# Will this change to a Trainium2 kernel pass its check?

The kernel runs 3 model parts in a row (gemma1b, dsv2, olmo1) on the 8 cores of one Trainium2 chip. It is written with Tile and Bass and kept as a source tree under src/, which a build step joins into one file. The check builds it, runs it in the instruction-level simulator with the race detector on, and compares the outputs with a reference. The source before the change passes.

## The change

~~~diff
--- a/src/olmo1/inputs.py
+++ b/src/olmo1/inputs.py
@@ -3,9 +3,8 @@
 def load_keys(k, chunk, after):
     h, b = divmod(CHUNK * chunk, 48)
     k.m["keys", chunk] = k.stream.load(k.sb["o_keys"][:, chunk % PLACES], k.ins["olmo1_k_past"][b : b + CHUNK, h, :, :].rearrange("b s e -> s b e"), after)
-def load_projection(k, i, k0, k1, after):
-    out, name = k.sb["o_w"][:, k0:k1, 256 * i : 256 * i + 256], "qkv"[i]
-    k.m.setdefault(("o_w", i), []).append(k.stream.load(out, tiles(k.ins[f"olmo1_w_{name}"], k0, k1), after))
+def load_projection(k, i, after):
+    k.m["o_w", i] = k.stream.load(k.sb["o_w"][:, i], tiles(k.ins[f"olmo1_w_{'qkv'[i]}"], 0, 16), after)
 def load_values(k, part, after):
     h, b = divmod(CHUNK * part, 48)
     out = k.sb["o_v0"][:, CHUNK * part : CHUNK * part + CHUNK, :] if part < 4 else k.sb[f"o_v{part - 3}"][:]
--- a/src/olmo1/plan.py
+++ b/src/olmo1/plan.py
@@ -1,7 +1,7 @@
 from src.common.kit import BF, F32
 def place(k):
     row = k.sb.row
-    row("B", 0, ("o_kT", [128, 96, 128], BF), ("o_w", [128, 16, 768], BF))
+    row("B", 0, ("o_kT", [128, 96, 128], BF), ("o_w", [128, 3, 16, 256], BF))
     row("C", 0, ("o_keys", [128, 4, 16, 128], BF))
     at = row("C", 0, ("o_v0", [128, 64, 128], BF), ("y1T", [128, 8, 2, 48], BF), ("o_c", [128, 16, 48], BF), ("o_sq", [128, 16, 48], BF),
              ("o_mix", [128, 8, 2, 48], BF))
--- a/src/olmo1/project.py
+++ b/src/olmo1/project.py
@@ -25,7 +25,7 @@
     k.pe.wait(k.m["o_cg"], k.m["o_w", i], k.banks.free[bank] if i == 0 else None)
     for part in (2 * i, 2 * i + 1):
         for j in range(16):
-            k.m["o_qkv"] = mm(k, out[:, part, :], k.sb["o_w"][:, j, 128 * part : 128 * part + 128], k.sb["o_cg"][:, j, :], j == 0, j == 15, mark=j == 15)
+            k.m["o_qkv"] = mm(k, out[:, part, :], k.sb["o_w"][:, i, j, 128 * (part % 2) : 128 * (part % 2) + 128], k.sb["o_cg"][:, j, :], j == 0, j == 15, mark=j == 15)
 def token_scales(k, bank):
     sb = k.sb
     scale = sb.tiny("o_scale", [128, 48], F32)
--- a/src/phases/dsv2.py
+++ b/src/phases/dsv2.py
@@ -20,18 +20,13 @@
 def stream_for_mlp(k, part):
     up = lambda name, k0, after: inputs.load_up(k, name, k0, k0 + 4, after)
     if part == 0:
-        up("gate", 0, [k.m["y", 0].ready, k.m["x1", 2], k.m["y_attn", 1]])
-        inputs.load_tiles(k, "w_o", 0, 16, k.m["y", 1].ready)
-        up("gate", 4, k.m["yr", 0].ready)
+        up("gate", 4, k.m["y", 1].ready)
     elif part == 1:
-        up("gate", 8, k.m["yr", 1].ready)
-        for name, k0 in (("gate", 12), ("up", 0)):
-            up(name, k0, k.m["kvT", 0].ready)
-    elif part == 2:
-        for k0 in (4, 8):
-            up("up", k0, k.m["kvT", 1].ready)
+        up("gate", 8, k.m["kvT", 0])
+        up("gate", 12, k.m["d_mix", 0])
     else:
-        up("up", 12, k.m["d_mix", 0].ready)
+        for k0 in (0, 4, 8, 12):
+            up("up", k0, k.m["xg", 0].ready)
         inputs.load_down(k, range(2), ())
 def first_half(k):
     project.latents(k, 0, 4)
@@ -73,9 +68,8 @@
     stream_for_mlp(k, 0)
     first_half(k)
     stream_for_mlp(k, 1)
+    second_half(k)
     stream_for_mlp(k, 2)
-    stream_for_mlp(k, 3)
-    second_half(k)
     finish.rows(k, 1, (2, 3))
     o_project.prepare(k)
     mlp.zero_rows(k)
--- a/src/phases/last.py
+++ b/src/phases/last.py
@@ -8,7 +8,7 @@
 from src.phases.keys import turn_keys
 from src.phases.mlp import UP
 def stream_for_olmo1(k):
-    d_inputs.load_down(k, range(2, 6), k.m["xg", 0].ready)
+    d_inputs.load_down(k, range(2, 6), ())
     k.m["kT free"] = k.m["up done", 2]
     for chunk, after in ((0, [k.m["d_mix", 1].ready, k.m["query", 1, 1]]), (1, ()), (2, [k.m["kn", 1, 1], k.m["d_v", 1]])):
         inputs.load_keys(k, chunk, after)
@@ -31,8 +31,7 @@
     down(0, 0, 1, 2, 3, banks=(5, 6, 7, 5))
     out.send(k, 1, 4)
     for i in range(3):
-        for k0 in (0, 8):
-            inputs.load_projection(k, i, k0, k0 + 8, k.m["down 1", 2])
+        inputs.load_projection(k, i, k.m["down 1", 2])
     up(1, 0)
     turn_keys(k, (4, 5), 0, 1)
     inputs.load_keys(k, 4, k.m["keys read", 0])
@@ -45,6 +44,7 @@
     project.send(k)
     turn_keys(k, (4, 5), 4, 5)
     inputs.load_values(k, 2, k.m["keys read", 2])
+    finish.rows(k, 2, (0, 1))
     out.start_scales(k, 1)
     up(1, 4)
     up(1, 5)
@@ -67,7 +67,6 @@
     turn_keys(k, (6, 7), 10, 11)
     inputs.load_values(k, 1, k.m["keys read", 5])
     inputs.load_wo(k, k.m["y1b", 0, 1])
-    finish.rows(k, 2, (0, 1))
     inputs.load_values(k, 4, k.m["rows", "y0_2"].read)
     inputs.load_values(k, 5, k.m["d_y", 1, 1].read)
     project.rotate(k, 4, 5)
--- a/src/phases/mlp.py
+++ b/src/phases/mlp.py
@@ -10,6 +10,9 @@
     inputs.load_down(k, 0, 3)
     inputs.load_down(k, 3, 7)
     d_inputs.load_tiles(k, "w_q", 0, 16, [k.m["head scale", "q", 1], k.m["xo"]])
+def stream_ahead(k):
+    d_inputs.load_tiles(k, "w_o", 0, 16)
+    d_inputs.load_up(k, "gate", 0, 4, [k.m["x1", 2], k.m["y_attn", 1]])
 def gemma1b_down(k, g, banks=(0, 1, 2)):
     for c in range(3):
         mlp.down_part(k, g, c, banks[c], c == 1)
@@ -38,6 +41,7 @@
         mlp.up_tile(k, g, j, UP[j % 2])
         for step in beside_up(k, n):
             step()
+    stream_ahead(k)
     act_tables.use(k, "exp")
     d_inputs.pad(k, [k.m["x1", 2], k.m["y_attn", 1]])
     for n, bank in enumerate((4, 5, 6, 7, 4, 5)):
~~~

## Review

The diff moves the loads of w_o and of the first gate quarter into a new stream_ahead in src/phases/mlp.py, and the load of w_o loses its wait on y 1. Which steps of src/phases/mlp.py stand before and after that place?

~~~text
$ cat -n src/phases/mlp.py | sed -n '1,75p'
1	from src.common import act_tables
2	from src.dsv2 import fold
3	from src.dsv2 import inputs as d_inputs
4	from src.gemma1b import attend, finish, inputs, mlp, out
5	UP = ((0, 2), (1, 3))
6	def stream_for_dsv2(k):
7	    inputs.load_up(k, "w_up", 1, 0, 9, k.m["hT", 0])
8	    d_inputs.load_kv(k)
9	    d_inputs.load_tiles(k, "w_lift", 0, 4)
10	    inputs.load_down(k, 0, 3)
11	    inputs.load_down(k, 3, 7)
12	    d_inputs.load_tiles(k, "w_q", 0, 16, [k.m["head scale", "q", 1], k.m["xo"]])
13	def gemma1b_down(k, g, banks=(0, 1, 2)):
14	    for c in range(3):
15	        mlp.down_part(k, g, c, banks[c], c == 1)
16	def beside_up(k, n):
17	    return {
18	        0: [lambda: attend.turn_probs(k, 1, 4), lambda: attend.mix(k, 1, 5)],
19	        1: [lambda: out.partial(k, 1, ((6, 0, 5, False), (7, 5, 4, True)))],
20	        2: [lambda: fold.turn_tables(k, 4)],
21	        9: [lambda: out.late_residual(k, 0, 4, 5)],
22	        11: [lambda: out.late_residual(k, 1, 4, 5)],
23	        12: [lambda: out.late_residual(k, 2, 4, 5)],
24	        13: [lambda: out.late_residual(k, 3, 4, 5)],
25	    }.get(n, []) + {
26	        7: [lambda: fold.fold_tile(k, "wkv", 0), lambda: fold.fold_tile(k, "wkv", 1)],
27	        8: [lambda: fold.fold_tile(k, "wkv", 2), lambda: fold.fold_tile(k, "wkv", 3)],
28	        9: [lambda: fold.fold_tile(k, "wkv", 4), lambda: fold.fold_lift(k, 0)],
29	        10: [lambda: fold.fold_tile(k, "wkv", 5), lambda: fold.fold_lift(k, 1)],
30	        11: [lambda: fold.fold_tile(k, "wkv", 6), lambda: fold.fold_lift(k, 2)],
31	        12: [lambda: fold.fold_tile(k, "wkv", 7), lambda: fold.fold_lift(k, 3)],
32	        13: [lambda: fold.fold_tile(k, "wkv", 8)],
33	    }.get(n, [])
34	def late(k, j):
35	    mlp.late_tile(k, 2, j, UP[j % 2])
36	def gemma1b_mlp(k):
37	    for n, (g, j) in enumerate([(g, j) for js in (range(4), range(4, 7)) for g in (0, 1) for j in js]):
38	        mlp.up_tile(k, g, j, UP[j % 2])
39	        for step in beside_up(k, n):
40	            step()
41	    act_tables.use(k, "exp")
42	    d_inputs.pad(k, [k.m["x1", 2], k.m["y_attn", 1]])
43	    for n, bank in enumerate((4, 5, 6, 7, 4, 5)):
44	        mlp.down_part(k, n // 3, n % 3, bank, n % 3 == 1)
45	        if n > 2:
46	            fold.fold_tile(k, "wq", n - 3)
47	    d_inputs.zero_down(k)
48	    late(k, 0)
49	    finish.start(k, 0, 7)
50	    fold.fold_tile(k, "wq", 3)
51	    finish.end(k, 0, 4)
52	    late(k, 1)
53	    finish.send(k, 0, 5)
54	    fold.fold_tile(k, "wq", 4)
55	    late(k, 2)
56	    finish.start(k, 1, 6)
57	    fold.fold_tile(k, "wq", 5)
58	    finish.end(k, 1, 7)
59	    fold.fold_tile(k, "wq", 6)
60	    late(k, 3)
61	    finish.send(k, 1, 4)
62	    for j in (7, 8):
63	        fold.fold_tile(k, "wq", j)
~~~

By the diff stream_ahead stands between lines 40 and 41, after the up tiles and before the pad and the down parts; these lines do not spell out where x1 2 and y_attn 1 are set. From d_inputs.load_tiles and load_up in the diff: which SBUF tiles do they write, and what wait is the default?

~~~text
$ cat -n src/dsv2/inputs.py | sed -n '1,60p'
1	import concourse.bass as bass
2	from src.common.consts import Batch
3	from src.common.kit import BF
4	from src.common.stream import tiles
5	from src.dsv2.config import FF, HIDDEN, PAD
6	def load_small(k):
7	    batch = Batch(k, k.pool, "dsv2_small")
8	    for name in ("cos", "sin"):
9	        batch.load(k.sb.tiny(f"d_{name}", [128, 2, 32], BF)[:], k.ins[f"dsv2_{name}"].rearrange("(i p) c -> p i c", p=128))
10	    k.m["dsv2_small"] = batch.mark()
11	def load_kv(k, after=()):
12	    kv, raw = tiles(k.ins["dsv2_w_kv"], 0, 16), k.sb["d_wkv_raw"]
13	    k.m["d_wkv_raw"] = [k.stream.load(raw[:, :, 0:128], kv[:, :, bass.ds((k.sp_pid // 2) * 128, 128)], after),
14	                        k.stream.load(raw[:, :, 128:192], kv[:, :, 512:576])]
15	def load_tiles(k, name, k0, k1, after=()):
16	    out = {"w_q": "d_wq_raw", "w_lift": "d_lift", "w_o": "d_wo"}[name]
17	    k.m.setdefault(("loaded", out), []).append(k.stream.load(k.sb[out][:, k0:k1, :], tiles(k.ins[f"dsv2_{name}"], k0, k1), after))
18	def load_up(k, name, k0, k1, after):
19	    out = k.sb[f"d_{name}"][:, FF * k0 : FF * k1].rearrange("p (k c) -> p k c", c=FF)
20	    k.m.setdefault(f"d_{name}", []).append(k.stream.load(out, tiles(k.ins[f"dsv2_w_{name}"], k0, k1), after))
21	def pad(k, after):
22	    k.pool.wait(after)
23	    for name in ("d_gate", "d_up"):
24	        k.m["d_pad"] = k.pool.done(k.nc.gpsimd.memset(k.sb[name][:, 16 * FF : 16 * FF + PAD], 0.0))
25	def zero_down(k):
26	    for rows in (slice(32, 64), slice(64, 128)):
27	        k.pool.wait(k.pool.last)
28	        k.m["d_down zeros"] = k.pool.done(k.nc.gpsimd.memset(k.sb["d_down"][rows, 5, :], 0.0))
29	def load_down(k, hidden, after):
30	    for j in hidden:
31	        rows = 128 if j < 5 else HIDDEN[5][1]
32	        src = k.ins["dsv2_w_down"][128 * j : 128 * j + rows, :]
33	        k.m.setdefault("d_down", []).append(k.stream.load(k.sb["d_down"][0:rows, j, :], src, [after, k.m["folded"], k.m["d_down zeros"]]))
~~~

The diff gives load_tiles for w_o no wait and gives o_w a new shape in its row; the earlier lines do not show where tiles lie. From row in the diff's plan hunk: which rows and offsets do the plans place, and which tiles share bytes with w_o and gate?

~~~text
$ grep -rnE 'row\(|at = |\[128, .*(BF|F32)\]\)' src
src/olmo1/plan.py:4:    row("B", 0, ("o_kT", [128, 96, 128], BF), ("o_w", [128, 16, 768], BF))
src/olmo1/plan.py:5:    row("C", 0, ("o_keys", [128, 4, 16, 128], BF))
src/olmo1/plan.py:6:    at = row("C", 0, ("o_v0", [128, 64, 128], BF), ("y1T", [128, 8, 2, 48], BF), ("o_c", [128, 16, 48], BF), ("o_sq", [128, 16, 48], BF),
src/olmo1/plan.py:9:    row("D", 36864, ("o_v1", [128, 16, 128], BF))
src/olmo1/plan.py:10:    at = row("D", 46272, ("o_v2", [128, 16, 128], BF), ("o_wo", [128, 16, 256], BF))
src/olmo1/plan.py:12:    at = row("D", 40960, ("o_e", [96, 128], F32), ("o_p", [96, 128], BF), ("o_pT", [128, 96], BF), ("o_qk", [128, 4, 48], BF),
src/olmo1/plan.py:15:    row("D", 25600, ("o_cg", [128, 16, 48], BF))
src/olmo1/plan.py:16:    row("D", 31232, ("o_s", [128, 96], F32))
src/gemma1b/inputs.py:20:def _by_row(k, name):
src/gemma1b/inputs.py:24:    batch.load(*_by_row(k, "w_k"))
src/gemma1b/inputs.py:27:    k.m[name] = k.stream.load(*_by_row(k, name), after)
src/gemma1b/plan.py:6:    row("A", 0, ("x_tok", [128, 3, 1152], BF), ("xT", [128, 9, 384], BF), ("w_k", [128, 9, 256], BF), ("w_v", [128, 9, 256], BF),
src/gemma1b/plan.py:9:    row("B", 0, ("w_gate", [128, KT * FF + PAD], BF), ("w_up", [128, KT * FF + PAD], BF), ("w_down", [128, 7, 1152], BF))
src/gemma1b/plan.py:10:    row("C", 22656, ("junk", [128, 3, 1152], BF), ("x48", [48, 1152], BF))
src/gemma1b/plan.py:11:    at = row("D", 0, ("mask", [128, 2, 384], BF), ("cos", [128, 3, 128], BF), ("sin", [128, 3, 128], BF), ("head_gains", [1, 512], BF),
src/gemma1b/plan.py:16:    at = row("D", at, ("mixT", [128, 2, 192], BF), ("cos_q", [128, 2, 128], BF), ("sin_q", [128, 2, 128], BF))
src/gemma1b/plan.py:18:    at = row("D", 32768, ("xo", [128, KT, OWN], BF), ("x1", [128, KT, OWN], F32), ("nsq", [128, KT, OWN], BF), ("yg", [128, KT, OWN], F32))
src/gemma1b/plan.py:20:        at = row("D", at, (f"h_src{g}", [128, KT, EACH], BF), (f"yr_src{g}", [128, KT + 2, EACH], BF))
src/gemma1b/plan.py:21:    at = row("D", at, ("y0_tok", [16, 1152], BF))
src/gemma1b/plan.py:24:        row("D", BLOCK * g + 4096, (f"y_src{g}", [128, 8, KT, EACH], BF), (f"y_dst{g}", [128, 8, KT, EACH], BF))
src/gemma1b/plan.py:25:    row("D", BLOCK * 2, ("hT2", [128, 8, KT, EACH], BF), ("hid2", [128, 7, 128], BF), ("gate2", [128, 7, 128], BF))
src/gemma1b/plan.py:26:    at = row("D", 43712, *((f"hT{g}", [128, 8, KT, EACH], BF) for g in (0, 1)), *((f"hid{g}", [128, 7, 128], BF) for g in (0, 1)),
src/gemma1b/qkv.py:31:    n, at = _rows(what, i), i + 3 * (what == "q")
src/gemma1b/out.py:22:    flat = lambda name: sb[f"{name}{a}"][:].rearrange("p s m t -> p s (m t)")
src/common/arena.py:7:        self.nc, self.tensors, self.tiny_at = nc, {}, ZONES["CONST"][0]
src/common/arena.py:8:        self.at = {}
src/common/arena.py:24:        at, self.tiny_at = self.tiny_at, self.tiny_at + (size + 31) // 32 * 32
src/common/arena.py:27:    def row(self, zone, at, *items):
src/common/consts.py:11:        base, at = c // width * width, c % width
src/common/consts.py:60:    batch, at = Batch(k, k.pool, "consts2"), 0
src/common/consts.py:67:    batch, at = k.gains_batch
src/common/consts.py:74:    raw, at = k.sb["gains_raw"], 0
src/dsv2/rows.py:8:    at = slice(128 * first, 128 * (first + count))
src/dsv2/plan.py:5:    row("C", 0, ("d_wq", [128, 9, 384], BF), ("d_wkv", [128, 9, 192], BF), ("d_lift", [128, 4, 512], BF), ("d_wo", [128, 16, 256], BF),
src/dsv2/plan.py:7:    at = row("C", 24704, ("d_wq_raw", [128, 16, 384], BF), ("d_wkv_raw", [128, 16, 192], BF))
src/dsv2/plan.py:9:    row("A", 0, ("d_gate", [128, 16 * FF + PAD], BF), ("d_up", [128, 16 * FF + PAD], BF))
src/dsv2/plan.py:10:    at = row("D", 43712, *((f"yr{h}", [128, 8, 11, 16], BF) for h in (0, 1)),
src/dsv2/plan.py:13:    at = row("D", at, ("qn", [128, 2, 256], BF), ("q_raw", [128, 256], BF), ("q_rot", [128, 256], BF), ("d_t1", [128, 128], F32),
src/dsv2/plan.py:17:    row("D", 56768, ("fold2", [128, 384], F32))
src/dsv2/plan.py:18:    row("D", 60096, ("x2", [128, 2, 256], F32))
(51 lines in all)
~~~

The grep lists row placements: src/dsv2/plan.py line 5 puts d_wo in C at 14464, after 6912, 3456 and 4096 bytes, and line 9 puts d_gate at A 0, where src/gemma1b/plan.py line 6 has x_tok and others. What are the full gemma1b items in A, B, C and D?

~~~text
$ cat -n src/gemma1b/plan.py | sed -n '1,34p'
1	from src.common.kit import BF, F32
2	from src.gemma1b.config import EACH, FF, GROUPS, KT, OWN, PAD
3	BLOCK = 8704
4	def place(k):
5	    row = k.sb.row
6	    row("A", 0, ("x_tok", [128, 3, 1152], BF), ("xT", [128, 9, 384], BF), ("w_k", [128, 9, 256], BF), ("w_v", [128, 9, 256], BF),
7	        ("w_q", [128, 9, 256], BF), ("w_o", [128, 2, 1152], BF),
8	        *((f"w_{way}{a}", [128, 8, 9, 16 - 8 * a], BF) for way in ("src", "dst") for a in (0, 1)))
9	    row("B", 0, ("w_gate", [128, KT * FF + PAD], BF), ("w_up", [128, KT * FF + PAD], BF), ("w_down", [128, 7, 1152], BF))
10	    row("C", 22656, ("junk", [128, 3, 1152], BF), ("x48", [48, 1152], BF))
11	    at = row("D", 0, ("mask", [128, 2, 384], BF), ("cos", [128, 3, 128], BF), ("sin", [128, 3, 128], BF), ("head_gains", [1, 512], BF),
12	             ("ck", [128, 3, 256], F32), ("sk", [128, 3, 256], F32), ("cq", [128, 2, 256], F32), ("sq", [128, 2, 256], F32),
13	             ("kT", [128, 2, 384], BF), ("qT", [128, 2, 192], BF), ("v", [128, 3, 256], BF), ("t1", [128, 2, 256], F32),
14	             ("t2", [128, 2, 256], F32), ("kr", [128, 2, 256], BF), ("prob", [128, 2, 384], F32), ("probn", [128, 2, 384], BF),
15	             ("probT", [128, 3, 192], BF))
16	    at = row("D", at, ("mixT", [128, 2, 192], BF), ("cos_q", [128, 2, 128], BF), ("sin_q", [128, 2, 128], BF))
17	    assert at <= 32768
18	    at = row("D", 32768, ("xo", [128, KT, OWN], BF), ("x1", [128, KT, OWN], F32), ("nsq", [128, KT, OWN], BF), ("yg", [128, KT, OWN], F32))
19	    for g in range(GROUPS):
20	        at = row("D", at, (f"h_src{g}", [128, KT, EACH], BF), (f"yr_src{g}", [128, KT + 2, EACH], BF))
21	    at = row("D", at, ("y0_tok", [16, 1152], BF))
22	    assert at <= 43712
23	    for g in range(GROUPS):
24	        row("D", BLOCK * g + 4096, (f"y_src{g}", [128, 8, KT, EACH], BF), (f"y_dst{g}", [128, 8, KT, EACH], BF))
25	    row("D", BLOCK * 2, ("hT2", [128, 8, KT, EACH], BF), ("hid2", [128, 7, 128], BF), ("gate2", [128, 7, 128], BF))
26	    at = row("D", 43712, *((f"hT{g}", [128, 8, KT, EACH], BF) for g in (0, 1)), *((f"hid{g}", [128, 7, 128], BF) for g in (0, 1)),
27	             ("act1", [128, 2, 128], BF))
28	    assert at <= 58304
~~~

src/gemma1b/plan.py line 6 puts x_tok at A 0 (6912 bytes), then xT, w_k and more under d_gate; line 10 starts C at 22656, where d_wo ends (14464 plus 8192). From the hunk in src/phases/dsv2.py: in which order do loads, halves and finish.rows stand?

~~~text
$ cat -n src/phases/dsv2.py | sed -n '1,80p'
1	from src.common import act_tables
2	from src.dsv2 import attend, inputs, lift, mlp, out, project
3	from src.gemma1b import finish
4	from src.gemma1b import mlp as g_mlp
5	from src.olmo1 import project as o_project
6	from src.phases.mlp import gemma1b_down, late
7	def queries(k, g, banks):
8	    for part, bank in zip((2, 0, 1), banks):
9	        project.query_tile(k, g, part, bank)
10	    project.rotate_queries(k, g, banks[0])
11	def lift_half(k, g, banks):
12	    a, b, c, d = banks
13	    lift.latent_squares(k, g)
14	    lift.keys(k, g, 0, a)
15	    lift.keys(k, g, 1, b)
16	    lift.latent_scales(k, g, c)
17	    lift.values(k, g, d)
18	    lift.scale_keys(k, g, 0, a)
19	    lift.scale_keys(k, g, 1, b)
20	def stream_for_mlp(k, part):
21	    up = lambda name, k0, after: inputs.load_up(k, name, k0, k0 + 4, after)
22	    if part == 0:
23	        up("gate", 0, [k.m["y", 0].ready, k.m["x1", 2], k.m["y_attn", 1]])
24	        inputs.load_tiles(k, "w_o", 0, 16, k.m["y", 1].ready)
25	        up("gate", 4, k.m["yr", 0].ready)
26	    elif part == 1:
27	        up("gate", 8, k.m["yr", 1].ready)
28	        for name, k0 in (("gate", 12), ("up", 0)):
29	            up(name, k0, k.m["kvT", 0].ready)
30	    elif part == 2:
31	        for k0 in (4, 8):
32	            up("up", k0, k.m["kvT", 1].ready)
33	    else:
34	        up("up", 12, k.m["d_mix", 0].ready)
35	        inputs.load_down(k, range(2), ())
36	def first_half(k):
37	    project.latents(k, 0, 4)
38	    for j in (4, 5, 6):
39	        late(k, j)
40	    act_tables.use(k, "gelu")
41	    g_mlp.late_act(k, 2)
42	    act_tables.use(k, "exp")
43	    project.rotate_keys(k, 0, 5)
44	    queries(k, 0, (5, 6, 7))
45	    lift_half(k, 0, (4, 5, 2, 3))
46	    project.latents(k, 1, 0)
47	    attend.scores(k, 0, 0, 6)
48	    attend.scores(k, 0, 1, 7)
49	    attend.softmax(k, 0, (6, 7))
50	    project.rotate_keys(k, 1, 1)
51	    queries(k, 1, (5, 0, 1))
52	    attend.turn_probs(k, 0, 0, 2)
53	    attend.turn_probs(k, 0, 1, 3)
54	    attend.mix(k, 0, 0, 6)
55	    attend.mix(k, 0, 1, 7)
56	def second_half(k):
57	    gemma1b_down(k, 2)
58	    lift_half(k, 1, (4, 5, 0, 1))
59	    out.w_o(k, 0, 3)
60	    out.residual(k, 0, 3)
61	    attend.scores(k, 1, 0, 4)
62	    attend.scores(k, 1, 1, 5)
63	    out.send(k, 0, 2)
64	    attend.softmax(k, 1, (4, 5))
65	    finish.rows(k, 0, (0, 1))
66	    finish.start(k, 2, 6)
67	    finish.end(k, 2, 7)
68	    attend.turn_probs(k, 1, 0, 2)
69	    attend.turn_probs(k, 1, 1, 3)
70	    attend.mix(k, 1, 0, 0)
71	    attend.mix(k, 1, 1, 1)
72	def dsv2_attention(k):
73	    stream_for_mlp(k, 0)
74	    first_half(k)
75	    stream_for_mlp(k, 1)
76	    stream_for_mlp(k, 2)
77	    stream_for_mlp(k, 3)
78	    second_half(k)
79	    finish.rows(k, 1, (2, 3))
80	    o_project.prepare(k)
~~~

Lines 63 and 65 run out.send and finish.rows inside second_half, which the change puts before the late loads of up; lines 70 to 71 mix half 1; who sets xg 0 is not shown. From finish.rows in the hunks of src/phases/last.py and src/phases/dsv2.py: what does it read, write and wait on, and where is yr set?

~~~text
$ cat -n src/gemma1b/finish.py | sed -n '1,62p'
1	from src.common.kit import ALU, F32, I32
2	from src.common.norms import squares, token_scale
3	from src.common.ops import act_copy, tt, turn
4	from src.gemma1b.config import EACH, KT
5	from src.gemma1b.mlp import total
6	from src.gemma1b.out import norm_end, norm_room, norm_start, own
7	def start(k, g, bank):
8	    y, ready = total(k, g, bank)
9	    k.banks.free[bank] = norm_start(k, g, y, ready, k.g["g_m2"])
10	def y0_of(k, g):
11	    return k.sb[f"yr_src{g}"][:, 0:9, :]
12	def end(k, g, bank):
13	    sb, y = k.sb, y0_of(k, g)
14	    a = norm_end(k, g, bank)
15	    k.dve.wait(a)
16	    sq, yg = norm_room(k, g)
17	    k.m["y0b", g] = tt(k.dve, y, yg, sb["x1"][:, :, own(g)], ALU.add)
18	    if g < 2:
19	        k.m["y0 sq", g] = squares(k, y, k.m["y0b", g], sq)
20	def send(k, g, bank):
21	    sb, src = k.sb, k.sb[f"yr_src{g}"]
22	    ones = [sb["twos"][:] if kt < 7 else sb["ones"][:] for kt in range(KT)]
23	    ready = [k.m["y0 sq", g], k.m["twos"]]
24	    scale = src.bitcast(F32)[:].rearrange("p a b -> p (a b)")[:, 72:88]
25	    a = token_scale(k, norm_room(k, g)[0], ready, scale, 2048, bank, ones)
26	    k.m["yr", g] = k.exchange.gather(sb[f"yr{g}"].bitcast(I32)[:].rearrange("p r a b -> p r (a b)"), src.bitcast(I32)[:].rearrange("p a b -> p (a b)"),
27	                                      "R p f -> S p R f", after=[a, k.m["y0b", g]])
28	def rows(k, g, banks):
29	    sb, done, before = k.sb, [], k.m.get("y0 read")
30	    k.pe.wait(k.m["y0b", g])
31	    for b, k0, k1 in ((banks[0], 0, 5), (banks[1], 5, 9)):
32	        k.pe.wait(k.banks.free[b])
33	        for kt in range(k0, k1):
34	            t = turn(k, k.banks.turn(b, EACH, 128, 128 * (kt - k0)), y0_of(k, g)[:, kt, :], k.c["ident"], mark=kt == k1 - 1)
35	        k.act.wait(t, before)
36	        e = k.banks.free[b] = act_copy(k, sb["y0_tok"][:, 128 * k0 : 128 * k1], k.banks.turn(b, EACH, 128 * (k1 - k0)))
37	        done.append(e)
38	    k.m["rows", f"y0_{g}"] = k.exchange.gather(k.rows[f"y0_{g}"][:, :, :], sb["y0_tok"][:], "R p f -> S R p f", after=done)
39	    k.m["y0 read"] = k.m["rows", f"y0_{g}"].read
~~~

Line 38 sends y0_tok to k.rows by exchange.gather and lines 30 to 35 wait on y0b, the bank and y0 read; yr is set in line 26, the setter of y is not shown. The possible hazards are shared bytes of d_wo or gate, banks 0 and 1, stream and exchange counts, and wait types. Where does Stream sit, and where does it wait?

~~~text
$ grep -rnE 'class |def |sem|% |Mark|\.ready' src/common/stream.py
1:from src.common.lanes import Mark
2:def tiles(dram, k0, k1, p=128):
4:class Stream:
5:    def __init__(self, k, depth=16):
7:        self.ring = [k.tc.alloc_semaphore(f"stream{i}") for i in range(depth)]
8:    def load(self, out, in_, after=()):
14:            sp.wait(Mark(self.ring[slot], 16 * turn))
16:        return Mark(self.ring[slot], 16 * (turn + 1))
~~~

Lines 7 to 16 show a ring of 16 semaphores and, in line 14, a wait on the slot's earlier turn, so fewer o_w loads shift the slots of later loads. From the waits in the diff: where are xg, kvT, d_mix, y, x1, y_attn, o_w and the loaded marks set or read, and who touches x_tok and y0_tok?

~~~text
$ grep -rnE 'm\["(xg|kvT|d_mix|y|x1|y_attn|o_w|yr)"|"loaded"|"(d_wo|o_w|x_tok|gains_raw)"\]|row\("C"|"y0_tok"\]|m\["(d_gate|d_pad)"\]' src
src/olmo1/inputs.py:7:    out, name = k.sb["o_w"][:, k0:k1, 256 * i : 256 * i + 256], "qkv"[i]
src/olmo1/project.py:25:    k.pe.wait(k.m["o_cg"], k.m["o_w", i], k.banks.free[bank] if i == 0 else None)
src/olmo1/project.py:28:            k.m["o_qkv"] = mm(k, out[:, part, :], k.sb["o_w"][:, j, 128 * part : 128 * part + 128], k.sb["o_cg"][:, j, :], j == 0, j == 15, mark=j == 15)
src/olmo1/plan.py:5:    row("C", 0, ("o_keys", [128, 4, 16, 128], BF))
src/olmo1/plan.py:6:    at = row("C", 0, ("o_v0", [128, 64, 128], BF), ("y1T", [128, 8, 2, 48], BF), ("o_c", [128, 16, 48], BF), ("o_sq", [128, 16, 48], BF),
src/gemma1b/inputs.py:16:        batch.load(k.sb["x_tok"][:, i, :], x[:, i, :])
src/gemma1b/inputs.py:19:    k.m["x"].append(k.stream.load(k.sb["x_tok"][:, 2, :], k.ins["gemma1b_x"][256:384, :]))
src/gemma1b/mlp.py:55:        k.m["y", g] = k.exchange.scatter(sb[f"y_dst{g}"][:], sb[f"y_src{g}"][:], "R p S k t -> S p R k t", after=[k.m["y part", g, i] for i in range(3)])
src/gemma1b/mlp.py:58:    k.pe.wait(k.m["y", g], k.banks.free[bank])
src/gemma1b/turn_x.py:12:        t = turn(k, k.banks.turn(b, 128, 128, 128 * i), k.sb["x_tok"][:, i, bass.ds(kt, 128, step=KT)], k.c["ident"], mark=i == 1)
src/gemma1b/turn_x.py:24:        k.m["rest", n] = turn(k, k.banks.turn(bank, 128, 128, 128 * (kt - 4 * n)), k.sb["x_tok"][:, 2, bass.ds(kt, 128, step=KT)],
src/gemma1b/turn_x.py:40:    k.m["x_ssq", i] = activate(k, sb["junk"][:, i, :], sb["x_tok"][:, i, :], ACT.Square, accum=sb["x_ssq"][:, i : i + 1])
src/gemma1b/plan.py:10:    row("C", 22656, ("junk", [128, 3, 1152], BF), ("x48", [48, 1152], BF))
src/gemma1b/finish.py:26:    k.m["yr", g] = k.exchange.gather(sb[f"yr{g}"].bitcast(I32)[:].rearrange("p r a b -> p r (a b)"), src.bitcast(I32)[:].rearrange("p a b -> p (a b)"),
src/gemma1b/finish.py:36:        e = k.banks.free[b] = act_copy(k, sb["y0_tok"][:, 128 * k0 : 128 * k1], k.banks.turn(b, EACH, 128 * (k1 - k0)))
src/gemma1b/finish.py:38:    k.m["rows", f"y0_{g}"] = k.exchange.gather(k.rows[f"y0_{g}"][:, :, :], sb["y0_tok"][:], "R p f -> S R p f", after=done)
src/gemma1b/out.py:31:    k.m["y_attn", a] = t
src/gemma1b/out.py:53:    sq = [squares(k, y[:, i], k.m["y_attn", a], _natural(sb["nsq"][:, :, cols], count)[:, i]) for i in range(count)]
src/gemma1b/out.py:69:    b = k.m["x1", g] = tt(k.dve, sb["x1"][:, :, t], yg, sb["xo"][:, :, t], ALU.add)
src/gemma1b/out.py:74:    k.m["x1 sq", g] = squares(k, k.sb["x1"][:, :, own(g)], k.m["x1", g], norm_room(k, g)[0])
src/phases/last.py:11:    d_inputs.load_down(k, range(2, 6), k.m["xg", 0].ready)
src/phases/last.py:13:    for chunk, after in ((0, [k.m["d_mix", 1].ready, k.m["query", 1, 1]]), (1, ()), (2, [k.m["kn", 1, 1], k.m["d_v", 1]])):
src/phases/mlp.py:42:    d_inputs.pad(k, [k.m["x1", 2], k.m["y_attn", 1]])
src/phases/dsv2.py:23:        up("gate", 0, [k.m["y", 0].ready, k.m["x1", 2], k.m["y_attn", 1]])
src/phases/dsv2.py:24:        inputs.load_tiles(k, "w_o", 0, 16, k.m["y", 1].ready)
src/phases/dsv2.py:25:        up("gate", 4, k.m["yr", 0].ready)
src/phases/dsv2.py:27:        up("gate", 8, k.m["yr", 1].ready)
src/phases/dsv2.py:29:            up(name, k0, k.m["kvT", 0].ready)
src/phases/dsv2.py:32:            up("up", k0, k.m["kvT", 1].ready)
src/phases/dsv2.py:34:        up("up", 12, k.m["d_mix", 0].ready)
src/common/consts.py:68:    raw = k.sb["gains_raw"]
src/common/consts.py:74:    raw, at = k.sb["gains_raw"], 0
src/dsv2/inputs.py:17:    k.m.setdefault(("loaded", out), []).append(k.stream.load(k.sb[out][:, k0:k1, :], tiles(k.ins[f"dsv2_{name}"], k0, k1), after))
src/dsv2/inputs.py:24:        k.m["d_pad"] = k.pool.done(k.nc.gpsimd.memset(k.sb[name][:, 16 * FF : 16 * FF + PAD], 0.0))
src/dsv2/mlp.py:6:    k.pe.wait(k.m["d_pad"], k.m[w], k.m["xg", h], k.banks.free[bank])
src/dsv2/project.py:11:    k.pe.wait(k.m["yr", g], k.m["d_wkv"], k.banks.free[bank])
src/dsv2/project.py:16:    k.dve.wait(t, k.m["yr", g])
src/dsv2/project.py:19:    k.m["kvT", g] = k.exchange.gather(sb[f"kvT{g}"][:].rearrange("p (r t) -> p r t", r=8), sb[f"kv_src{g}"][:], "R p t -> S p R t", after=[e])
src/dsv2/project.py:26:    k.pe.wait(k.m["yr", g], k.m["d_wq"], k.banks.free[bank])
src/dsv2/project.py:30:    k.dve.wait(t, k.m["yr", g])
(54 lines in all)
~~~

The grep shows kvT as a gather (src/dsv2/project.py line 19) and yr gathers passed whole to pe.wait; it stops at 40 of 54 lines, so row C of src/dsv2/plan.py and the setter of d_mix are not shown. From line 5 of that plan: what lies around d_wo and d_gate?

~~~text
$ cat -n src/dsv2/plan.py | sed -n '1,30p'
1	from src.common.kit import BF, F32
2	from src.dsv2.config import FF, GROUPS, PAD
3	def place(k):
4	    row = k.sb.row
5	    row("C", 0, ("d_wq", [128, 9, 384], BF), ("d_wkv", [128, 9, 192], BF), ("d_lift", [128, 4, 512], BF), ("d_wo", [128, 16, 256], BF),
6	        ("d_down", [128, 6, 2048], BF))
7	    at = row("C", 24704, ("d_wq_raw", [128, 16, 384], BF), ("d_wkv_raw", [128, 16, 192], BF))
8	    assert at <= k.sb.at["d_down"] + 5 * 4096
9	    row("A", 0, ("d_gate", [128, 16 * FF + PAD], BF), ("d_up", [128, 16 * FF + PAD], BF))
10	    at = row("D", 43712, *((f"yr{h}", [128, 8, 11, 16], BF) for h in (0, 1)),
11	             *((f"kvT{h}", [128, 512], BF) for h in (0, 1)), *((f"kv_src{h}", [128, 64], BF) for h in (0, 1)),
12	             *((f"k_raw{h}", [128, 128], BF) for h in (0, 1)))
13	    at = row("D", at, ("qn", [128, 2, 256], BF), ("q_raw", [128, 256], BF), ("q_rot", [128, 256], BF), ("d_t1", [128, 128], F32),
14	        ("d_t2", [128, 128], F32), ("d_cosT", [128, 256], BF), ("d_sinT", [128, 256], BF), ("d_mix_src", [128, 2, 128], BF),
15	        ("k_rot", [128, 256], BF), ("kn", [128, 2, 256], BF), ("fold", [128, 384], F32))
16	    assert k.sb.at["fold"] == 58304 and at <= 60096
17	    row("D", 56768, ("fold2", [128, 384], F32))
18	    row("D", 60096, ("x2", [128, 2, 256], F32))
19	    row("D", 0, ("lat_sq0", [128, 4, 128], BF), ("lat_r0", [128, 128], F32), ("d_prob0", [128, 2, 128], F32), ("d_probn0", [128, 2, 128], BF),
20	        ("d_probT0", [128, 2, 128], BF), ("d_v", [128, 2, 256], BF), ("d_mix0", [128, 8, 2, 128], BF))
21	    row("D", 8704, ("lat_sq1", [128, 4, 128], BF), ("lat_r1", [128, 128], F32), ("d_probn1", [128, 2, 256], BF), ("d_probT1", [128, 2, 256], BF))
22	    row("D", 13312, ("d_mix1", [128, 8, 2, 128], BF))
23	    row("D", 17408, ("xg1", [128, 8, 258], BF), ("d_prob1", [128, 2, 256], F32))
24	    row("D", 27136, ("xg0", [128, 8, 258], BF), ("xg_src", [128, 2, 258], BF))
25	    row("D", 12288, ("x2_sq", [128, 2, 256], BF))
26	    row("D", 0, ("r2", [128, 256], F32), ("d_a", [128, 6, 128], BF))
27	    row("D", 3584, ("y1_tok", [128, 2, 256], BF), *((f"d_hid{g}", [128, 6, n], BF) for g, (_, n) in enumerate(GROUPS)), ("y1b", [128, 2, 256], BF))
28	    row("D", 8704, *((f"d_y_src{g}", [128, 8, 2, n], BF) for g, (_, n) in enumerate(GROUPS)))
29	    for g, place_ in enumerate((58560, 43712, 32768)):
30	        row("D", place_, (f"d_y_dst{g}", [128, 8, 2, GROUPS[g][1]], BF))
~~~

Line 5 sums to 22656 for the end of d_wo, d_down starts there, and d_wq_raw sits at 24704; line 9 gives d_gate and d_up. Banks 0 and 1 under the moved finish.rows, o_w, and the exchange engines are still open. From the last.py hunks: what stands around both places of finish.rows and the loads of o_w?

~~~text
$ cat -n src/phases/last.py | sed -n '10,82p'
10	def stream_for_olmo1(k):
11	    d_inputs.load_down(k, range(2, 6), k.m["xg", 0].ready)
12	    k.m["kT free"] = k.m["up done", 2]
13	    for chunk, after in ((0, [k.m["d_mix", 1].ready, k.m["query", 1, 1]]), (1, ()), (2, [k.m["kn", 1, 1], k.m["d_v", 1]])):
14	        inputs.load_keys(k, chunk, after)
15	def dsv2_mlp_and_olmo1(k):
16	    up = lambda g, j: mlp.up_tile(k, g, j, UP[j % 2])
17	    def down(g, *quads, banks=(0, 1, 2, 3)):
18	        for n in quads:
19	            mlp.down(k, g, n // 2, n % 2, banks[n], n % 2 == 1)
20	    act_tables.use(k, "silu")
21	    out.start_scales(k, 0)
22	    warm(k, 4, 5)
23	    out.end_scales(k, 0, 5)
24	    for j in range(6):
25	        up(0, j)
26	    mlp.silu(k, 0)
27	    out.w_o(k, 1, 4)
28	    inputs.load_keys(k, 3, k.m["d_out", 1])
29	    mlp.product(k, 0)
30	    out.residual(k, 1, 4)
31	    down(0, 0, 1, 2, 3, banks=(5, 6, 7, 5))
32	    out.send(k, 1, 4)
33	    for i in range(3):
34	        for k0 in (0, 8):
35	            inputs.load_projection(k, i, k0, k0 + 8, k.m["down 1", 2])
36	    up(1, 0)
37	    turn_keys(k, (4, 5), 0, 1)
38	    inputs.load_keys(k, 4, k.m["keys read", 0])
39	    up(1, 1)
40	    turn_keys(k, (4, 5), 2, 3)
41	    inputs.load_keys(k, 5, k.m["keys read", 1])
42	    up(1, 2)
43	    up(1, 3)
44	    mlp.finish(k, 0, 6)
45	    project.send(k)
46	    turn_keys(k, (4, 5), 4, 5)
47	    inputs.load_values(k, 2, k.m["keys read", 2])
48	    out.start_scales(k, 1)
49	    up(1, 4)
50	    up(1, 5)
51	    out.end_scales(k, 1, 4)
52	    mlp.silu(k, 1)
53	    mlp.product(k, 1)
54	    act_tables.use(k, "exp")
55	    up(2, 0)
56	    turn_keys(k, (4, 5), 6, 7)
57	    inputs.load_values(k, 3, k.m["keys read", 3])
58	    up(2, 1)
59	    project.center(k, 4)
60	    down(1, 0, 1)
61	    turn_keys(k, (6, 7), 8, 9)
62	    inputs.load_values(k, 0, k.m["keys read", 4])
63	    for i in range(3):
64	        project.project(k, i, 5)
65	    project.token_scales(k, 4)
66	    down(1, 2, 3)
67	    turn_keys(k, (6, 7), 10, 11)
68	    inputs.load_values(k, 1, k.m["keys read", 5])
69	    inputs.load_wo(k, k.m["y1b", 0, 1])
70	    finish.rows(k, 2, (0, 1))
71	    inputs.load_values(k, 4, k.m["rows", "y0_2"].read)
72	    inputs.load_values(k, 5, k.m["d_y", 1, 1].read)
73	    project.rotate(k, 4, 5)
74	    up(2, 2)
75	    attend.scores(k, 0, 96, 4)
76	    up(2, 3)
77	    attend.turn_scores(k, 4, 5, 6)
78	    attend.softmax(k, 5, 6)
79	    mlp.finish(k, 1, 7)
80	    for name in ("y0_0", "y0_1", "y0_2"):
81	        k.finished.output(k.sp, name)
82	    up(2, 4)
~~~

The diff passes whole gathers to the stream and moves finish.rows, and earlier lines do not show how exchange works. From k.exchange.gather in src/gemma1b/finish.py: which engine triggers an exchange, which semaphores does it raise, and what do ready, read and a whole gather mean for a wait?

~~~text
$ grep -rnE '^(class|    def|def) |sp\b|sem|\.read|ready|Mark\(|wait\(|dma|trigger|clear' src/common/exchange.py
4:class Exchange:
5:    def __init__(self, k):
8:    def _send(self, after, out, in_, **word):
10:        pool.wait(after)
12:        arrived, read = self.k.tc.alloc_semaphore(f"arrived{n}"), self.k.tc.alloc_semaphore(f"read{n}")
13:        trigger = pool.eng.remote_dma_broadcast_einops(out, in_, remote_sem=arrived, local_sem=read, **word)
14:        mark = Mark(arrived, trigger.ins.remote_sem_inc())
15:        mark.read = Mark(read, pool.eng.remote_dma_broadcast_local_sem_inc)
16:        mark.ready = after
17:        self.all_read.append(mark.read)
19:    def prime(self):
25:    def gather(self, out, in_, word, after=()):
27:    def scatter(self, out, in_, word, after=()):
~~~

Lines 42 to 49 put finish.rows between up(1, 3) and out.start_scales(k, 1); exchange triggers on pool with its own arrived and read semaphores, so its trigger is not queued behind the stream's own waits. From mlp.up_tile in src/dsv2/mlp.py: does each up tile empty banks 0 and 1 and set their free mark before finish.rows takes them?

~~~text
$ cat -n src/dsv2/mlp.py | sed -n '1,60p'
1	from src.common.kit import ACT, ALU
2	from src.common.ops import act_copy, activate, copy, mm, tt
3	from src.dsv2.config import FF, GROUPS, HIDDEN, half
4	def _product(k, g, j, w, bank):
5	    (_, n), (h, c0), h0 = GROUPS[g], half(g), HIDDEN[j][0]
6	    k.pe.wait(k.m["d_pad"], k.m[w], k.m["xg", h], k.banks.free[bank])
7	    for kt in range(16):
8	        t = mm(k, k.banks.acc(bank, 128, n), k.sb[w][:, FF * kt + h0 : FF * kt + h0 + 128], k.sb[f"xg{h}"][:, kt // 2, 128 * (kt % 2) + c0 : 128 * (kt % 2) + c0 + n],
9	               kt == 0, kt == 15, mark=kt == 15)
10	    return t
11	def zero_rows(k):
12	    for g in range(3):
13	        for rows in (slice(32, 64), slice(64, 128)):
14	            k.pool.wait(k.pool.last)
15	            k.m["d_zeros"] = k.pool.done(k.nc.gpsimd.memset(k.sb[f"d_hid{g}"][rows, 5, :], 0.0))
16	def _a(k, g):
17	    c0 = half(g)[1]
18	    return k.sb["d_a"][:, :, c0 : c0 + GROUPS[g][1]]
19	def up_tile(k, g, j, banks):
20	    sb, (c0, n), size = k.sb, GROUPS[g], HIDDEN[j][1]
21	    for w, bank, out in (("d_gate", banks[0], _a(k, g)), ("d_up", banks[1], sb[f"d_hid{g}"])):
22	        t = _product(k, g, j, w, bank)
23	        k.dve.wait(t, k.m["r2", half(g)[0]], k.m["d_hid", 1] if g == 2 else None, k.m["d_zeros"])
24	        k.m["d_ab", g] = k.banks.free[bank] = tt(k.dve, out[0:size, j, 0:n], k.banks.acc(bank, size, n), sb["r2"][0:size, c0 : c0 + n], ALU.mult)
25	def _parts(j0, j1):
26	    return [(slice(0, 128), slice(j0, min(j1, 5)))] * (j0 < 5) + [(slice(0, HIDDEN[-1][1]), slice(5, 6))] * (j1 == 6)
27	def silu(k, g, j0=0, j1=6):
28	    k.act.wait(k.m["d_ab", g])
29	    for rows, tiles in _parts(j0, j1):
30	        a = _a(k, g)[rows, tiles, :]
31	        k.m["d_silu", g] = activate(k, a, a, ACT.Silu)
32	def product(k, g, j0=0, j1=6):
33	    k.dve.wait(k.m["d_silu", g])
34	    for rows, tiles in _parts(j0, j1):
35	        hid = k.sb[f"d_hid{g}"][rows, tiles, :]
36	        k.m["d_hid", g] = tt(k.dve, hid, _a(k, g)[rows, tiles, :], hid, ALU.mult)
37	def down(k, g, i, quad, bank, on_act):
38	    sb, n, src = k.sb, GROUPS[g][1], k.sb[f"d_y_src{g}"]
39	    y = k.banks.acc(bank, 128, 4 * n).rearrange("p (s t) -> p s t", s=4)
40	    k.pe.wait(k.m["d_down"], k.m["d_hid", g], k.banks.free[bank])
41	    for s in range(4):
42	        m = 2 * (4 * quad + s) + i
43	        for j in range(6):
44	            t = mm(k, y[:, s, :], sb["d_down"][:, j, 128 * m : 128 * m + 128], sb[f"d_hid{g}"][:, j, :], j == 0, j == 5, mark=j == 5)
45	    lane = k.act if on_act else k.dve
46	    lane.wait(t)
47	    out = src[:, 4 * quad : 4 * quad + 4, i, :]
48	    e = k.banks.free[bank] = act_copy(k, out, y) if on_act else copy(k.dve, out, y)
49	    k.m["d_y part", g, i, quad] = e
50	    dst = sb[f"d_y_dst{g}"]
51	    if quad and g == 2:
52	        k.m["d_y", g, i] = k.exchange.scatter(dst[:, :, i, :], src[:, :, i, :], "R p S t -> S p R t", after=[k.m["d_y part", g, i, b] for b in (0, 1)])
53	    elif quad and i:
54	        parts = [k.m["d_y part", g, a, b] for a in (0, 1) for b in (0, 1)]
55	        k.m["d_y", g, 0] = k.m["d_y", g, 1] = k.exchange.scatter(dst[:], src[:], "R p S i t -> S p R i t", after=parts)
56	def finish(k, g, bank, tiles=(0, 1)):
57	    sb, (c0, n), count = k.sb, GROUPS[g], len(tiles)
58	    y, tile_ = k.banks.acc(bank, 128, count * n), slice(tiles[0], tiles[-1] + 1)
59	    k.pe.wait([k.m["d_y", g, i] for i in tiles], k.banks.free[bank])
60	    for r in range(8):
~~~

Lines 22 to 24 of src/dsv2/mlp.py show that each up tile empties its bank into SBUF and sets the free mark, which finish.rows waits on in its line 32. The full chain behind x1 2 for x_tok and other users of D near y0_tok stay open. Does the changed kernel pass?

## Verdict

1. The change loads d_wo and gate tiles 0 to 3 earlier, puts the four up loads behind xg 0 ready, stores o_w by projection, and moves finish.rows(k, 2).
2. d_wo lies at C 14464 to 22656 (6912 + 3456 + 4096, then 8192). In src/gemma1b/plan.py line 10 starts C at 22656, so the load without a wait likely meets no live tile.
3. d_gate starts on x_tok and xT. Before, y 0 ready, x1 2 and y_attn 1 guarded it; now x1 2 and y_attn 1 do. x_tok is read in src/gemma1b/turn_x.py lines 12, 24 and 40, work that likely feeds x1. Not every link was read, so this is the heaviest risk; it likely holds.
4. Later gate and up loads follow on the same stream, behind y 1 ready, kvT 0, d_mix 0 and xg 0 ready. down tiles 2 to 5 come after the up loads, which hold the xg 0 wait. Exchanges trigger on pool with their own semaphores, and out.send stands before the xg 0 wait, so no cycle was found.
5. o_w keeps its size and its wait on down 1; the write [:, i] and the read [:, i, j, 128 * (part % 2)] agree. The ring of 16 waits for a slot's earlier turn.
6. finish.rows waits on its banks, and up_tile frees each bank after the DVE multiply that empties it. y0_tok is guarded by y0 read. Moving it earlier leaves load_values 4 behind the same read mark. Other D users of those bytes stay partly open.

Forecast: passes.

## The check

~~~text
tile_stack_gemma1b_dsv2_olmo1.py: 47 modules, 1855 lines
Relative error of output 0 in the simulator: 5.175e-03
Relative error of output 1 in the simulator: 6.809e-03
Relative error of output 2 in the simulator: 7.753e-03
1 passed
~~~

## What the pass rests on

The run passed, which left open what carries it. A candidate is the bank wait in line 32 of src/gemma1b/finish.py, since finish.rows(k, 2) now follows up(1, 3) on banks 1 and 3. From mlp.finish in src/phases/last.py: does any PE step there wait on DVE work later than up(1, 3)?

~~~text
$ cat -n src/dsv2/mlp.py | sed -n '56,85p'
56	def finish(k, g, bank, tiles=(0, 1)):
57	    sb, (c0, n), count = k.sb, GROUPS[g], len(tiles)
58	    y, tile_ = k.banks.acc(bank, 128, count * n), slice(tiles[0], tiles[-1] + 1)
59	    k.pe.wait([k.m["d_y", g, i] for i in tiles], k.banks.free[bank])
60	    for r in range(8):
61	        t = mm(k, y, k.c["ident"], sb[f"d_y_dst{g}"][:, r, tile_, :], r == 0, r == 7, mark=r == 7)
62	    k.dve.wait(t)
63	    cols, y = slice(c0, c0 + n), y.rearrange("p (i t) -> p i t", i=count)
64	    e = k.banks.free[bank] = tt(k.dve, sb["y1b"][:, tile_, cols], y, sb["x2"][:, tile_, cols], ALU.add)
65	    for i in tiles:
66	        k.m["y1b", g, i] = e
~~~

In lines 59 to 64 PE waits on d_y and its own bank before its matmuls, and DVE follows without a PE wait after it. Between up(1, 3) and finish.rows, src/phases/last.py also has project.send and turn_keys. From turn_keys, imported from src/phases/keys.py: which banks does it give its halves?

~~~text
$ grep -rnE . src/phases/keys.py
1:from src.olmo1 import keys
2:def turn_keys(k, banks, *halves):
3:    for n in halves:
4:        keys.turn_half(k, n // 2, n % 2, banks[n % 2], n % 2 == 1)
~~~

Lines 2 to 4 give half 4 the first bank and half 5 the second, with a last argument that is true for odd halves, and call turn_half in src/olmo1/keys.py. From that import: which waits does PE take there, and does the drain on an engine order it behind the DVE read of bank 1?

~~~text
$ grep -rnE . src/olmo1/keys.py
1:from src.common.ops import act_copy, copy, turn
2:from src.olmo1.config import CHUNK, PLACES
3:def turn_half(k, chunk, part, bank, on_act):
4:    sb = k.sb
5:    k.pe.wait(k.m["keys", chunk], k.banks.free[bank])
6:    for i in range(8):
7:        t = turn(k, k.banks.turn(bank, 128, 128, 128 * i), sb["o_keys"][:, chunk % PLACES, 8 * part + i, :], k.c["ident"], mark=i == 7)
8:    k.m["keys read", chunk] = t
9:    pair = CHUNK * chunk + 8 * part
10:    out, src = sb["o_kT"][:, pair : pair + 8, :].rearrange("p a s -> p (a s)"), k.banks.turn(bank, 128, 1024)
11:    lane = k.act if on_act else k.dve
12:    lane.wait(t, k.m["kT free"])
13:    e = k.banks.free[bank] = act_copy(k, out, src) if on_act else copy(k.dve, out, src)
14:    k.m.setdefault("o_kT", []).append(e)
~~~

PE waits there on the keys of chunk 2 and on bank 4 or 5, freed by the earlier halves 2 and 3, so neither follows the DVE read in up(1, 3). Left between is project.send in src/olmo1/project.py: does it, or any helper there, make PE wait on DVE?

~~~text
$ grep -rnE '^def |\.wait\(|exchange' src/olmo1/project.py
4:def prepare(k):
7:    dve.wait(k.m["tables"], k.m["gains"])
9:    dve.wait(a)
11:    k.pool.wait(k.pool.last)
13:def send(k):
14:    k.m["y1T"] = k.exchange.gather(k.sb["y1T"][:], k.sb["y1b"][:, :, 0:48], "R p m t -> S p R m t", after=[k.m["y1b", 0, 1]])
15:def center(k, bank):
18:    k.dve.wait(k.m["y1T"], t)
20:    k.dve.wait(k.m["o_c"])
23:def project(k, i, bank):
25:    k.pe.wait(k.m["o_cg"], k.m["o_w", i], k.banks.free[bank] if i == 0 else None)
29:def token_scales(k, bank):
33:    k.act.wait(t)
35:def rotate(k, bank, qkv_bank):
38:    dve.wait(k.m["o_qkv"], k.m["o_scale"], k.m["rows", "y0_2"].read)
41:    k.pe.wait(a, k.m["o_rot"], k.banks.free[bank])
44:    dve.wait(t)
46:    dve.wait(k.m["o_q"])
~~~

src/olmo1/project.py line 14 shows that send is only an exchange behind y1b, so in the lines read no wait of PE between up(1, 3) and finish.rows(k, 2) reaches the DVE reads of up(1, 2) or up(1, 3); half 4 waits on bank 4, which DVE freed in half 2, before both. What does the check report when just group 2 loses the bank wait in src/gemma1b/finish.py line 32?

For group 2 the wait on k.banks.free[b] in src/gemma1b/finish.py line 32 guards PSUM banks 0 and 1. In its new place finish.rows(k, 2) follows up(1, 2) and up(1, 3), whose products in these banks DVE reads in src/dsv2/mlp.py line 24. The PE waits read in between concern d_y, keys and banks 4, 5 and 6, freed before those reads. Without the wait, the turns on PE would overwrite a bank with nothing ordering them behind the DVE read, so the race detector should report a write against a read. Groups 0 and 1 keep their wait.

~~~diff
--- a/src/gemma1b/finish.py
+++ b/src/gemma1b/finish.py
@@ -29,7 +29,7 @@
     sb, done, before = k.sb, [], k.m.get("y0 read")
     k.pe.wait(k.m["y0b", g])
     for b, k0, k1 in ((banks[0], 0, 5), (banks[1], 5, 9)):
-        k.pe.wait(k.banks.free[b])
+        k.pe.wait(k.banks.free[b] if g < 2 else None)
         for kt in range(k0, k1):
             t = turn(k, k.banks.turn(b, EACH, 128, 128 * (kt - k0)), y0_of(k, g)[:, kt, :], k.c["ident"], mark=kt == k1 - 1)
         k.act.wait(t, before)
~~~

Data race: the race detector likely stops the run with RaceCondition on PSUM bank 0 or 1, between a PE turn of finish.rows for group 2 and the DVE read of an up tile of group 1.

~~~text
tile_stack_gemma1b_dsv2_olmo1.py: 47 modules, 1855 lines
E   concourse.bass_interp.WorkerRaceCondition: Worker process crashed during simulation: 1 (exit code 1), 2 (exit code 1), 3 (exit code 1), 4 (exit code 1), 5 (exit code 1), 6 (exit code 1), 7 (exit code 1), 8 (exit code 1)
E   Worker 1 raised bass_rust.PsumBankConflict: PSUM bank conflict (core 0): PE WRITE(bank0) and the earlier DVE READ(bank0) both use PSUM bank 0, partitions 0-31, and nothing orders them: the earlier instruction is DVE instruction #233 and engine PE is only synchronized with DVE instructions through #232. Two engines may not access one 2048-byte PSUM bank within the same 32-partition quadrant at the same time, reads included and whether or not their bytes overlap (here partitions 0-127 on DVE and 0-15 on PE): the bank is one single-ported RAM per partition and the hardware does not arbitrate. On trn2 the NEFF runs to completion and NRT reports TRAINIUM_NC_ERROR_TYPE_PSUM_COLLISION (NRT_EXEC_COMPLETED_WITH_ERR, code 1004), a colliding read can return corrupted data and a colliding Activation or DVE write is mostly dropped; measured for every pairing of a PE write, an Activation read or write and a DVE read or write in one block, clean across quadrants and across banks. Order the two with a semaphore wait, or put them on different banks. (neuron-cc's scheduler fences such pairs, in a 
E   Prior Instruction I-3023 : DVE TensorTensor wait:S[lane_pe]>=237 out=[dt.bfloat16@timed_kernel/d_a_202_set+304:[[768, 128], [1, 80]]] in=[dt.float32@bank0_set:[[512, 128], [1, 80]], dt.float32@timed_kernel/r2_201_set+48:[[256, 128], [1, 80]]] op=AluOpType.mult  update:S[lane_dve]++1 layer=timed_kernel
E   Current Instruction I-3119 :  PE Matmult out=[dt.bfloat16@bank0_set:[[1024, 16], [1, 128]]] in=[dt.bfloat16@timed_kernel/ident_244_set:[[128, 128], [1, 128]], dt.bfloat16@timed_kernel/yr_src2_138_set:[[176, 128], [1, 16]]] start_tensor_calc=True stop_tensor_calc=True is_transpose=True tile_size=(128, 32) tile_position=(0, 0)  layer=timed_kernel
E   Prior READ AP: PhysicalAccessPattern(ap=[[512, 128], [1, 80]], offset=0, dtype=dt.float32, dynamic_ap_info=None, memref='bank0', memsetref='bank0_set', shape_register=None, bass_ap=None)
E   Current WRITE AP: PhysicalAccessPattern(ap=[[1024, 16], [1, 128]], offset=0, dtype=dt.bfloat16, dynamic_ap_info=None, memref='bank0', memsetref='bank0_set', shape_register=None, bass_ap=None)
E   Prior Instruction Traceback:
E     File "test_sim_stack_gemma1b_dsv2_olmo1.py", line 1161, in test_tile_stack_gemma1b_dsv2_olmo1
E       _rtest()
E     File "test_sim_stack_gemma1b_dsv2_olmo1.py", line 867, in test_tile_stack_gemma1b_dsv2_olmo1
E       _ret = tile_stack_gemma1b_dsv2_olmo1_kernel(tc, ins, outs)
E     File "src/main.py:26, in tile_stack_gemma1b_dsv2_olmo1_kernel
E       schedule__run(k)
E     File "src/schedule.py:8, in schedule__run
E       phases_last__dsv2_mlp_and_olmo1(k)
E     File "src/phases/last.py:41, in phases_last__dsv2_mlp_and_olmo1
E       up(1, 2)
E     File "src/phases/last.py:16, in <lambda>
E       up = lambda g, j: dsv2_mlp__up_tile(k, g, j, phases_mlp__UP[j % 2])
E     File "src/dsv2/mlp.py:24, in dsv2_mlp__up_tile
E       k.m["d_ab", g] = k.banks.free[bank] = common_ops__tt(k.dve, out[0:size, j, 0:n], k.banks.acc(bank, size, n), sb["r2"][0:size, c0 : c0 + n], common_kit__ALU.mult)
E     File "src/common/ops.py:14, in common_ops__tt
E       return lane.done(lane.eng.tensor_tensor(out=out, in0=a, in1=b, op=op))
E   Current Instruction Traceback:
E     File "test_sim_stack_gemma1b_dsv2_olmo1.py", line 1161, in test_tile_stack_gemma1b_dsv2_olmo1
E       _rtest()
E     File "test_sim_stack_gemma1b_dsv2_olmo1.py", line 867, in test_tile_stack_gemma1b_dsv2_olmo1
E       _ret = tile_stack_gemma1b_dsv2_olmo1_kernel(tc, ins, outs)
E     File "src/main.py:26, in tile_stack_gemma1b_dsv2_olmo1_kernel
E       schedule__run(k)
E     File "src/schedule.py:8, in schedule__run
E       phases_last__dsv2_mlp_and_olmo1(k)
E     File "src/phases/last.py:47, in phases_last__dsv2_mlp_and_olmo1
E       gemma1b_finish__rows(k, 2, (0, 1))
E     File "src/gemma1b/finish.py:34, in gemma1b_finish__rows
E       t = common_ops__turn(k, k.banks.turn(b, gemma1b_config__EACH, 128, 128 * (kt - k0)), gemma1b_finish__y0_of(k, g)[:, kt, :], k.c["ident"], mark=kt == k1 - 1)
E     File "src/common/ops.py:6, in common_ops__turn
E       inst = k.nc.tensor.transpose(out, in_, ident)
E   (The other workers' errors are in this exception's `raised`, and on stderr.)
1 failed
~~~

## Why

In src/phases/last.py the change moves finish.rows(k, 2, (0, 1)) to a place soon after up(1, 2) and up(1, 3), whose products DVE reads from PSUM in src/dsv2/mlp.py line 24. That line sets k.banks.free, and src/gemma1b/finish.py line 32 makes PE wait on it before turning into the bank. Without that wait for group 2 the run failed: worker 1 raised PsumBankConflict, because nothing ordered PE's write to bank 0 behind DVE's read from up(1, 2). The forecast had named a data race; the report is a bank conflict. The runs do not isolate the earlier d_wo and gate loads, the later up loads or the o_w layout.

To carry away: finish.rows for group 2 passed in both places with its wait on the bank's free mark, and failed in the new place without it.

Read before the verdict: src/phases/mlp.py:1-75, src/dsv2/inputs.py:1-60, src/gemma1b/plan.py:1-34, src/phases/dsv2.py:1-80, src/gemma1b/finish.py:1-62, src/dsv2/plan.py:1-30, src/phases/last.py:10-82, src/dsv2/mlp.py:1-60.
